# Will this change to a Trainium2 kernel pass its check?

The kernel runs 3 model parts in a row (retnet, t5enc, opt) on the 8 cores of one Trainium2 chip. It is written with Tile and Bass and kept as a source tree under src/, which a build step joins into one file. The check builds it, runs it in the instruction-level simulator with the race detector on, and compares the outputs with a reference. The source before the change passes.

## The change

~~~diff
--- a/src/common/handover.py
+++ b/src/common/handover.py
@@ -5,6 +5,7 @@
         self.arrival = None
     def give(self, block, b, c0=0, c1=OWN):
         self.arrival = block.gather((self.landing(b)[:, :, c0:c1], self.own(b)[:, c0:c1]), read=block.take())
+        return self.arrival
 class Output:
     def __init__(self, nc, ids, out):
         self.nc, self.ids, self.out = nc, ids, out
--- a/src/retnet/ffn.py
+++ b/src/retnet/ffn.py
@@ -24,17 +24,17 @@
     turn_rows(L, L.hr[b][:, 0], L.hid[b], "hidden")
 def share_hid(L, b):
     own, sibling = (rows(L.hr[b][:, slot]) for slot in range(2))
-    L.ffn_block.pair(sibling, own, L.ffn_block.take(), L.ffn_block.take())
+    L.arrival = L.ffn_block.pair(sibling, own, L.ffn_block.take(), L.ffn_block.take())
 def down_proj(L, b):
     pair = lambda k, i: (L.hr[b][:, k // NE, k % NE, :], L.wdn[k][:, :, i * P : (i + 1) * P])
     total = PartialSum(L, "d", NE, pair, "out")
     total.run()
     y = L.tile("yp", [P, PAIRS, 2, P])
     total.leave(y, L.x1[b])
-    L.ffn_block.scatter(L.parts[b], y, slice(0, 2), L.ffn_block.take(), L.ffn_block.take())
+    L.arrival = L.ffn_block.scatter(L.parts[b], y, slice(0, 2), L.ffn_block.take(), L.ffn_block.take())
 def finish(L, b):
     add_parts(L.nc, L.next.own(b), L.x1[b][:], L.parts[b])
-    L.next.give(L.rows_block, b)
+    L.arrival = L.next.give(L.rows_block, b)
 def store(L, b):
     L.output.store(b, L.next.landing(b))
 
--- a/src/retnet/outproj.py
+++ b/src/retnet/outproj.py
@@ -23,5 +23,5 @@
     if b in EARLY:
         L.mix_block.gather((L.x1r[b][:], L.x1s[b][:]))
     else:
-        L.ffn_block.gather((L.x1r[b][:], L.x1s[b][:]), read=L.ffn_block.take())
+        L.arrival = L.ffn_block.gather((L.x1r[b][:], L.x1s[b][:]), read=L.ffn_block.take())
 
--- a/src/retnet/steps.py
+++ b/src/retnet/steps.py
@@ -14,8 +14,7 @@
 qk5 gate4 M4 rope5 O0 v5 V5 X0 O1 s5 fade5 g5 G5 X1
 pv5 ln5 o2 gate5 r2 T5 close
 """
-FFN = "open_ffn m5 O3 X2 U0 X3 O4 H0 U1 X4 O5 X5 close"
-LAST = "open_rows U2 H1 D0 U3 H2 D1 F0 U4 H3 D2 F1 U5 H4 D3 F2"
+FFN = "open_ffn m5 O3 X2 U0 X3 O4 H0 U1 X4 O5 H1 X5 hold close"
 class RetNet(Layer):
     def __init__(self, program):
         super().__init__(program, "retnet", 0, PLACES, SETS)
@@ -56,6 +55,7 @@
     "T": attention.turn_mix, "m": attention.share_mix, "M": chain(attention.turn_mix, attention.share_mix),
     "o": outproj.project_mix, "r": outproj.residual, "O": chain(outproj.project_mix, outproj.residual),
     "X": outproj.send_x1, "U": chain(ffn.second_rms, ffn.up_proj, ffn.gelu),
+    "hold": lambda L: L.stream.hold(L.arrival),
     "H": chain(ffn.turn_hid, ffn.share_hid), "D": ffn.down_proj, "F": ffn.finish, "S": ffn.store,
 }
 
--- a/src/schedule.py
+++ b/src/schedule.py
@@ -7,9 +7,14 @@
 from src.t5enc import plan as t5enc_plan
 from src.t5enc import steps as t5enc
 RETNET_TO_T5ENC = (
-    ("t5enc", "load_bias load_up gains x0"), ("retnet", "H5 D4 F3"), ("t5enc", "x1"), ("retnet", "D5 F4"),
-    ("t5enc", "x2 kp0,0 r0 ke0,0"), ("retnet", "F5 close S0 S1 S2 S3"), ("t5enc", "q0,0 x3 k1,0 q1,0 x4 x5"),
-    ("retnet", "S4 S5"), ("t5enc", "load_gate load_out kp0,1 r1 ke0,1"),
+    ("t5enc", "tiles load_gains wk0"), ("retnet", "open_rows U2 D0 hold"), ("t5enc", "wk1"), ("retnet", "H2 hold"), ("t5enc", "wq0"),
+    ("retnet", "U3 D1 hold"), ("t5enc", "wq1"), ("retnet", "H3 F0 U4 D2 hold"), ("t5enc", "wv0"),
+    ("retnet", "H4 hold"), ("t5enc", "wv1"), ("retnet", "F1 U5"), ("t5enc", "gains x0"),
+    ("retnet", "H5 hold"), ("t5enc", "bias0"), ("retnet", "D3 hold"), ("t5enc", "bias1"),
+    ("retnet", "F2 D4 hold"), ("t5enc", "bias2"), ("retnet", "F3"), ("t5enc", "x1"),
+    ("retnet", "D5 hold"), ("t5enc", "bias3"), ("retnet", "F4"), ("t5enc", "x2 kp0,0 r0 ke0,0"),
+    ("retnet", "F5 hold close"), ("t5enc", "q0,0 x3 k1,0 q1,0 load_up"),
+    ("retnet", "S0 S1 S2 S3"), ("t5enc", "x4 x5 load_out"), ("retnet", "S4 S5"), ("t5enc", "load_gate kp0,1 r1 ke0,1"),
 )
 keep_apart(
     retnet_plan.PLACES, "hr parts yp wdn wdn3 x1 x1_early",
@@ -26,8 +31,7 @@
     "rows xn_full w0 h m mix hid stats res1 bias mask eps bn mv rstd first_gb first_gb32 vrow vcol own_gb own_gb32")
 banks_apart(t5enc_plan.SETS, "down", opt_plan.SETS, "acc t")
 ORDER = (
-    ("retnet", "begin"), ("retnet", retnet.ATTENTION), ("t5enc", "load_kqv"), ("retnet", retnet.FFN),
-    ("t5enc", "tiles load_gains"), ("retnet", retnet.LAST),
+    ("retnet", "begin"), ("retnet", retnet.ATTENTION), ("retnet", retnet.FFN),
     *RETNET_TO_T5ENC,
     ("t5enc", t5enc.ATTENTION), ("t5enc", t5enc.FFN),
     *T5ENC_TO_OPT,
--- a/src/t5enc/loads.py
+++ b/src/t5enc/loads.py
@@ -2,10 +2,12 @@
 from src.common.hw import CORES, KT, OWN, P
 from src.common.stream import Load
 from src.t5enc.config import FT, T, ZW
-def _projection(L, name):
-    tile = L.tile(name.replace("_", ""), [P, KT, OWN])
-    setattr(L, name.replace("_", ""), tile)
-    return Load(name, tile, tile[:], L.ins[name][:, :].rearrange("(a p) n -> p a n", p=P))
+def load_projection(L, kind, part):
+    n = KT // 2
+    tile = L.tile(f"w{kind}", [P, n, OWN], slot=part)
+    getattr(L, f"w{kind}").tiles[part * n] = tile
+    src = L.ins[f"w_{kind}"][part * n * P : (part + 1) * n * P, :].rearrange("(a p) n -> p a n", p=P)
+    L.stream.load(Load(f"w_{kind}{part}", tile, tile[:], src))
 def _bias_window(L, h):
     pb = L.ins["pos_bias"]
     window = bass.AP(tensor=pb.tensor if hasattr(pb, "tensor") else pb, offset=h * (2 * T - 1), ap=[[1, P], [1, ZW]])
@@ -16,11 +18,9 @@
     L.stream.load(
         Load("g_a", L.gv, L.gv[:], L.ins["g_a"][:].rearrange("(a n) -> a n", n=P)),
         Load("g_m", L.gv2, L.gv2[:], L.ins["g_m"][:].rearrange("(a n) -> a n", a=1)))
-def load_kqv(L):
-    L.stream.load(_projection(L, "w_k"), _projection(L, "w_q"), _projection(L, "w_v"))
-def load_bias(L):
-    L.Z = L.tiles("Z", [P, ZW])
-    L.stream.load(*(_bias_window(L, h) for h in range(4)))
+def load_bias(L, h):
+    L.Z[h] = L.tile("Z", [P, ZW], slot=h)
+    L.stream.load(_bias_window(L, h))
 def load_output_weights(L):
     L.wo = L.tile("wo", [P, KT, OWN])
     L.stream.load(Load("w_o", L.wo, L.wo[:], L.ins["w_o"][:, :].rearrange("(i p) n -> p i n", p=P)))
--- a/src/t5enc/plan.py
+++ b/src/t5enc/plan.py
@@ -20,7 +20,7 @@
         ("hidall0", ALL_HALF, FT), ("gs", 4 * HALF, 2), ("us", 4 * HALF, 2), ("ge", 4 * HALF, 2), ("hid", 2 * HALF, 4)),
     lay(R4 + 45056, ("Rh", 4 * T), ("hidall1_last", ALL_HALF)),
     lay(R5, ("wg", 2 * KT * FT * P)),
-    lay(PROJ, ("wk", 2 * KT * OWN), ("wq", 2 * KT * OWN), ("wv", 2 * KT * OWN)),
+    lay(PROJ, ("wk", KT * OWN, 2), ("wq", KT * OWN, 2), ("wv", KT * OWN, 2)),
     lay(PROJ, ("x1all1", 2 * ALL_HALF)),
     lay(R6, ("x1all0", 2 * ALL_HALF)),
     lay(R7, ("junk", ROWS)),
--- a/src/t5enc/qkv.py
+++ b/src/t5enc/qkv.py
@@ -5,7 +5,7 @@
     weights = {"k": L.wk, "q": L.wq}[which]
     cols = slice(h * HALF, (h + 1) * HALF)
     mine = slice(pair * P, (pair + 1) * P)
-    return Sum(L, which, [P, HALF], KT, lambda kt: (weights[:, kt, mine], L.xT[:, kt, cols]), "acc")
+    return Sum(L, which, [P, HALF], KT, lambda kt: (weights[kt][:, mine], L.xT[:, kt, cols]), "acc")
 def _evacuate(L, which, ps, pair, h):
     {"k": _evacuate_k, "q": _evacuate_q}[which](L, ps, pair, h)
 def project_kq(L, which, pair, h):
@@ -23,6 +23,6 @@
         out=L.qT[:, pair, h * TH : (h + 1) * TH, ::-1], in0=ps[:].rearrange("p (a b) -> p a b", b=P), scalar=0.125,
         in1=L.R[:, h * HALF : (h + 1) * HALF].rearrange("p (a b) -> p a b", b=P), op0=ALU.mult, op1=ALU.mult)
 def project_v(L, tt):
-    total = Sum(L, "v", [P, OWN], KT, lambda kt: (L.xT[:, kt, tt * P : (tt + 1) * P], L.wv[:, kt, :]), "acc")
+    total = Sum(L, "v", [P, OWN], KT, lambda kt: (L.xT[:, kt, tt * P : (tt + 1) * P], L.wv[kt]), "acc")
     return total.chunks(4, 0.52, lambda ps: times_rows(L.nc, L.v[:, tt, :], ps[:], L.rstd[:, tt : tt + 1]))
 
--- a/src/t5enc/steps.py
+++ b/src/t5enc/steps.py
@@ -2,6 +2,7 @@
 from src.common.hw import CORES, F32, OWN, P
 from src.common.program import Layer
 from src.common.steps import Fillers
+from src.common.stream import Pieces
 from src.t5enc import attention, ffn, loads, outproj, qkv, start
 from src.t5enc.config import FT, HALF, PAIRS, T, TT
 from src.t5enc.down import down, late_rows
@@ -26,7 +27,8 @@
         super().__init__(program, "t5enc", 1, PLACES, SETS)
         self.fill = Fillers()
         self.u = attention.units(self)
-        self.early, self.PT, self.y1, self.sq, self.gu = {}, {}, {}, {}, {}
+        self.wk, self.wq, self.wv = (Pieces() for _ in range(3))
+        self.early, self.Z, self.PT, self.y1, self.sq, self.gu = {}, {}, {}, {}, {}, {}
     def inlet(self):
         self.x = self.tile("x", [P, CORES, TT, OWN])
         self.xs = self.tile("xs", [P, TT, OWN])
@@ -55,8 +57,8 @@
 STEPS = {
     "open_first": open_first, "open_second": open_second, "open_hidden": open_hidden, "open_rows": open_rows,
     "close": lambda L: L.exchange.close(),
-    "tiles": start.start_tiles, "load_gains": loads.load_gains, "load_kqv": loads.load_kqv,
-    "load_bias": loads.load_bias, "load_out": loads.load_output_weights, "load_up": loads.load_up,
+    "tiles": start.start_tiles, "load_gains": loads.load_gains, "bias": loads.load_bias,
+    **{f"w{kind}": lambda L, part, kind=kind: loads.load_projection(L, kind, part) for kind in "kqv"}, "load_out": loads.load_output_weights, "load_up": loads.load_up,
     "load_gate": loads.load_gate, "load_down": loads.load_down,
     "gains": start.turn_gains, "x": start.take, "r": start.statistics,
     "k": lambda L, pair, h: now(L, qkv.project_kq(L, "k", pair, h)),
~~~

## Review

The diff calls L.stream.hold(L.arrival) and imports Pieces from src.common.stream, while no hunk adds either one. This read of src/common/stream.py, reached from that import, asks whether hold and Pieces exist, what hold makes the load queue wait for, and on which engine the loads are issued.

~~~text
$ cat -n src/common/stream.py | sed -n '1,70p'
1	from contextlib import contextmanager
2	from itertools import groupby
3	from typing import NamedTuple
4	from src.common.order import after_all
5	LANES = {"bulk": 12, "paced": 3, "pool": 2}
6	LANDED = 16
7	class Load(NamedTuple):
8	    name: str
9	    tile: object
10	    out: object
11	    src: object
12	    queue: str = "sync"
13	class Pieces:
14	    def __init__(self, tiles=None):
15	        self.tiles = tiles or {}
16	    def __getitem__(self, k):
17	        first = max(n for n in self.tiles if n <= k)
18	        return self.tiles[first][:, k - first]
19	class Batch:
20	    def __init__(self, stream, lane, done):
21	        self.stream, self.lane, self.done = stream, lane, done
22	        self.counts, self.landed = {}, {}
23	    def issue(self, load):
24	        queue = getattr(self.stream.nc, load.queue)
25	        sem = self.stream.next_semaphore("pool" if load.queue == "gpsimd" else self.lane)
26	        count = self.counts.get(sem, 0)
27	        if count:
28	            queue.wait_ge(sem, count)
29	        queue.dma_start(out=load.out, in_=load.src).then_inc(sem, LANDED)
30	        self.counts[sem] = count + LANDED
31	        self.landed[load.name] = sem, self.counts[sem]
32	        self.done.setdefault(self.landed[load.name], []).extend([] if load.tile is None else [load.tile])
33	    def wait(self, engine, name):
34	        engine.wait_ge(*self.landed[name])
35	class Stream:
36	    def __init__(self, tc):
37	        self.tc, self.nc = tc, tc.nc
38	        self.rings = {lane: [tc.alloc_semaphore(f"{lane}{i}") for i in range(n)] for lane, n in LANES.items()}
39	        self.turns = dict.fromkeys(LANES, 0)
40	        self.held, self.counted = [], {}
41	    def hold(self, *instructions):
42	        self.held += instructions
43	    def next_semaphore(self, lane):
44	        ring, turn = self.rings[lane], self.turns[lane]
45	        self.turns[lane] += 1
46	        return ring[turn % len(ring)]
47	    @contextmanager
48	    def section(self, name, done=None, lane="bulk"):
49	        done = {} if done is None else done
50	        with self.tc.tile_critical(name=name, done=done) as marker:
51	            batch = Batch(self, lane, done)
52	            batch.marker = marker
53	            yield batch
54	        self.counted |= dict.fromkeys((sem.num for sem in batch.counts), marker)
55	    def load(self, *loads, lane="bulk", after=()):
56	        for _, group in groupby(loads, key=lambda one: id(one.tile)):
57	            group = list(group)
58	            with self.section(f"load_{group[0].name}", lane=lane) as batch:
59	                for one in group:
60	                    batch.issue(one)
61	            held, self.held, after = [*after, *self.held], [], ()
62	            after_all(self.tc, batch.marker, held, "held back for the exchanges beside it")
63	        return batch.marker
~~~

Both exist: hold (lines 41-42) collects instructions, load (lines 55-63) orders the next marker after them, loads go to nc.sync by default, and 12 bulk semaphores rotate (lines 5, 43-46). From the diff's plan.py hunk: at which offsets do wk, wq, wv, Z, gains and load_up's tiles lie?

~~~text
$ cat -n src/t5enc/plan.py | sed -n '1,60p'
1	from src.common.arena import lay, plan
2	from src.common.floor import CONSTANTS, R1, R2, R3, R4, R5, R6, R7
3	from src.common.hw import CORES, D, KT, OWN, P
4	from src.t5enc.config import FT, HALF, PAIRS, T, TT, ZW
5	ALL_HALF = 2 * CORES * HALF
6	ROWS = 2 * D
7	PROJ = R5 + 20480
8	OWNED = R7 + 8256
9	PLACES = plan(
10	    lay(R1, ("x", TT * ROWS)),
11	    lay(R1, ("mixall", PAIRS * ALL_HALF, 2)),
12	    lay(R1, ("hidall1", ALL_HALF, FT - 1)),
13	    lay(R2, ("xT", 2 * KT * T)),
14	    lay(R2, ("wd", 2 * CORES * FT * OWN)),
15	    lay(R3, ("wu", 2 * KT * FT * P)),
16	    lay(R4,
17	        ("kT", 2 * PAIRS * T), ("qT", 2 * PAIRS * T), ("v", 2 * TT * OWN), ("Z", 2 * ZW, 4),
18	        ("SB", 4 * T, 3), ("P", 2 * T, 4), ("PT", 4 * TT * HALF, 2)),
19	    lay(R4,
20	        ("hidall0", ALL_HALF, FT), ("gs", 4 * HALF, 2), ("us", 4 * HALF, 2), ("ge", 4 * HALF, 2), ("hid", 2 * HALF, 4)),
21	    lay(R4 + 45056, ("Rh", 4 * T), ("hidall1_last", ALL_HALF)),
22	    lay(R5, ("wg", 2 * KT * FT * P)),
23	    lay(PROJ, ("wk", 2 * KT * OWN), ("wq", 2 * KT * OWN), ("wv", 2 * KT * OWN)),
24	    lay(PROJ, ("x1all1", 2 * ALL_HALF)),
25	    lay(R6, ("x1all0", 2 * ALL_HALF)),
26	    lay(R7, ("junk", ROWS)),
27	    lay(R7, ("wo", 2 * KT * OWN)),
28	    lay(R7 + ROWS, ("late_rows", ROWS)),
29	    lay(OWNED, ("xs", 2 * TT * OWN), ("x1res", 4 * T), ("mix", 2 * PAIRS * T), ("x1g", 4 * T), ("R", 4 * T)),
30	    lay(OWNED + 6144, ("yown", 2 * OWN, 4)),
31	    lay(OWNED + 9216, ("last_rows", ROWS // 2, 2), ("more_rows", ROWS)),
32	    lay(OWNED + 12288, ("ssall1", 4 * HALF)),
33	    lay(OWNED + 15360,
34	        ("sq", 2 * HALF, 2), ("flip", 2 * P), ("ones", 2 * P), ("gT", 4 * KT), ("gT2", 32), ("gv", 2 * P),
35	        ("gv2", 2 * OWN), ("ms", 32, 2), ("rstd", 32), ("newton", 32, 3), ("rstdh", 32), ("hi", 32, 2),
36	        ("lo", 32, 2), ("ssown", 4 * HALF), ("ssall0", 4 * HALF), ("nmax", 32, 4), ("rsum", 32, 4)),
37	    within=(0, CONSTANTS),
38	)
39	SETS = {"acc": (7, 6), "turned": (4, 5), "R": (3, 2), "down": (5, 6)}
~~~

The lines place wk, wq, wv at PROJ = R5 + 20480 (lines 7, 23), wu at R3, Z in R4 after kT, qT, v, gains in OWNED + 15360; lines 22-25 stack wg and x1all1 near PROJ. The diff keeps retnet_plan.PLACES apart in schedule.py, so: which retnet tiles lie in R1 to R7, at what offsets?

~~~text
$ cat -n src/retnet/plan.py | sed -n '1,60p'
1	from src.common.arena import lay, plan
2	from src.common.floor import CONSTANTS, R1, R3, R7
3	from src.common.hw import CORES, D, KT, OWN, P
4	from src.retnet.config import DK, DV, FIRST, H, LATER_WORDS, NB, NE, NJ, X1_WORDS
5	BLOCK_T = 2 * KT * P
6	MIX = 2 * H * NE * P
7	X1 = 2 * CORES * X1_WORDS
8	VALUES = 81920
9	TURNED = VALUES + 3 * X1
10	PROJ = TURNED + 24672
11	LATE = R7 - 5952
12	SCALARS = "bn mv ve negm rstd shift ss2 mse2 rs2".split()
13	PLACES = plan(
14	    lay(R1, ("own_rows", 1056), ("ones", 2 * P), ("ga8", 2 * OWN)),
15	    lay(R1 + 2048, ("xown", 2 * LATER_WORDS)),
16	    lay(R1 + 3 * MIX,
17	        ("xr", 3 * CORES * OWN * 2), ("cs", 2 * NB * P, 2), ("gap", 4 * NB * P), ("zero", 1024), ("squares", 1024)),
18	    lay(R1, ("mr", MIX, NB)),
19	    lay(R3, ("wo", 2 * H * NE * OWN), ("wup", 2 * CORES * NJ * DV)),
20	    lay(VALUES, ("V", 2 * DV, NB), ("qk", 8 * P, NB)),
21	    lay(VALUES, ("x1r", X1, 3)),
22	    lay(TURNED, ("xT", BLOCK_T, len(FIRST)), ("xall", 2 * CORES * LATER_WORDS)),
23	    lay(TURNED, ("wdn", BLOCK_T, 3), ("yp", 2 * D // 2, 2)),
24	    lay(TURNED + 4 * BLOCK_T + 2048, ("x1", 4 * OWN, NB - 2)),
25	    lay(PROJ,
26	        ("wq", 2 * KT * DK), ("wk", 2 * KT * DK), ("wv", 2 * KT * DV), ("wg", 2 * KT * DV),
27	        ("turn", 2 * NB * P, 2), ("rope", 8 * P, 4)),
28	    lay(PROJ, ("hr", 4 * DV, NB), ("parts", 6 * OWN, NB), ("x1r5", X1), ("hid", 2 * DV, 2)),
29	    lay(LATE,
30	        ("pT", 2 * NB * P, 2), ("mixg", 2 * DV, 2), *((name, 32, 2) for name in SCALARS),
31	        ("gaT", 64), ("own_cols", 32), ("sums", 64), ("ss", 32), ("ss_later", 32), ("mse", 32)),
32	    lay(R7, ("x1r_early", X1, 2), ("xs", 2 * NB * OWN), ("wdn3", BLOCK_T), ("x1_early", 4 * OWN, 2)),
33	    lay(R7 + 17472, ("fade", 4 * NB * P), ("sg", 2 * DV, 3)),
34	    lay(R7 + 23616,
35	        ("mixT", 2 * DV, 4), ("x1s", 2 * X1_WORDS, 3), ("x1b", 2 * OWN, 2), ("x1junk", 2 * OWN),
36	        ("rs", 32), ("rv", 32), ("leps", 32), ("mse16", 32)),
37	    within=(0, CONSTANTS),
38	)
39	SETS = {"any": tuple(range(8)), "out": (0, 1, 2, 3), "up": (4, 5), "hidden": (6, 7)}
~~~

The t5enc plan gives regions only by the names R1 to R7, imported from src.common.floor on its line 2, so byte offsets are not shown yet. This read of src/common/floor.py asks for the numeric start of each region, needed to tell whether wk, wq and wv at PROJ meet tiles that are still live.

~~~text
$ cat -n src/common/floor.py | sed -n '1,40p'
1	R1 = 0
2	R2 = 24576
3	R3 = 49152
4	R4 = 73728
5	R5 = 128000
6	R6 = 168960
7	R7 = 181248
8	CONSTANTS = 212544
~~~

R5 is 128000, so PROJ is 148480, and the retnet lines stack wq to rope from TURNED + 24672 and mixT, x1s from R7 + 23616; sizes need KT, OWN, DV. The diff uses what gather, pair and scatter return and moves H1 before close: where are these methods, take, close, both open steps, tile, keep_apart and after_all defined?

~~~text
$ grep -rnE 'def (gather|pair|scatter|take|close|open_ffn|open_rows|tile|keep_apart|after_all|held|parse|start_tiles|turn_gains|turn_rows|banks_apart|lay|plan)\b|\.counted|^(KT|OWN|P|D|CORES|T|TT|FT|ZW|HALF|DV|DK|NB|NE|H|NJ|X1_WORDS|LATER_WORDS|PAIRS|EARLY|FIRST)\b.* =|"(open_ffn|open_rows|close)":' src
src/retnet/config.py:2:T, H, DK, DV = 768, 8, 256, 512
src/retnet/config.py:3:NB = T // P
src/retnet/config.py:4:NJ = PAIR
src/retnet/config.py:5:NE = DV // P
src/retnet/config.py:8:FIRST = (0, 1, 2)
src/retnet/config.py:10:LATER_WORDS = LATER * (NJ * P + 2)
src/retnet/config.py:11:X1_WORDS = NJ * P + 2
src/retnet/config.py:12:EARLY = (0, 1)
src/retnet/start.py:17:def start_tiles(L):
src/retnet/steps.py:38:def open_ffn(L):
src/retnet/steps.py:44:def open_rows(L):
src/retnet/steps.py:46:def close(L):
src/retnet/steps.py:49:    "begin": begin, "open_mix": open_mix, "open_ffn": open_ffn, "open_rows": open_rows, "close": close,
src/retnet/attention.py:39:def turn_rows(L, out, src, at="any"):
src/common/arena.py:13:def lay(at, *rows):
src/common/arena.py:20:def plan(*floors, within=(0, SBUF_BYTES)):
src/common/arena.py:29:def keep_apart(held, held_names, early, early_names):
src/common/arena.py:35:def banks_apart(held, held_sets, early, early_sets):
src/common/arena.py:53:    def tile(self, name, shape, dtype=BF, slot=None, skip=0):
src/common/stream.py:40:        self.held, self.counted = [], {}
src/common/stream.py:54:        self.counted |= dict.fromkeys((sem.num for sem in batch.counts), marker)
src/common/order.py:7:def after_all(tc, later, earlier, reason):
src/common/steps.py:2:def parse(word):
src/common/exchange.py:15:        self.tc, self.cc, self.counted = tc, cc, counted
src/common/exchange.py:18:    def take(self):
src/common/exchange.py:21:        self.counted[sem.sem.num] = wait = self.cc.wait_inc(sem, n, **how)
src/common/exchange.py:36:    def gather(self, *pairs, sem=None, pattern=TO_ALL, read=None):
src/common/exchange.py:62:    def pair(self, dst, src, sem, read=None):
src/common/exchange.py:74:    def scatter(self, buf, src, part, sem, read):
src/common/exchange.py:90:        self.counted, self.blocks = {}, []
src/common/exchange.py:98:        self.block = Block(self.tc, cc, list(cc.sems[asked - sems :]), readers, self.counted)
src/common/exchange.py:101:    def close(self):
src/common/hw.py:2:P = 128
src/common/hw.py:3:CORES = 8
src/common/hw.py:4:PAIRS = CORES // 2
src/common/hw.py:5:D = 2048
src/common/hw.py:6:OWN = D // CORES
src/common/hw.py:7:KT = D // P
src/opt/config.py:2:T = 384
src/opt/steps.py:17:    emit = lambda: seen_by_sync(L.tc, L.exchange.counted, L.stream.counted)
(58 lines in all)
~~~

That list puts gather, pair, scatter, take and close in src/common/exchange.py and after_all in src/common/order.py, with KT 16, OWN 256, DV 512, X1_WORDS NJ*P + 2. From exchange.py line 18 on: does each method return an instruction that hold can use, what does that instruction wait for, and what does take count?

~~~text
$ cat -n src/common/exchange.py | sed -n '1,80p'
1	from concourse import bass
2	from src.common.hw import CORES, ENG, GROUPS
3	from src.common.routes import ANY, SHARE, SWAP, address, engines_to
4	RING = 64
5	TO_ALL = "R p f -> S p R f"
6	ROWS_TO_ALL = "R p f -> S (R p) f"
7	def rows(ap):
8	    names = " ".join("abcdef"[: len(ap.shape) - 1])
9	    return ap if len(ap.shape) == 2 else ap.rearrange(f"p {names} -> p ({names})")
10	def slots(ap):
11	    names = " ".join("abcdef"[: len(ap.shape) - 2])
12	    return ap if len(ap.shape) == 3 else ap.rearrange(f"p r {names} -> p r ({names})")
13	class Block:
14	    def __init__(self, tc, cc, sems, readers, counted):
15	        self.tc, self.cc, self.counted = tc, cc, counted
16	        self.readers, self.free = sems[:readers], sems[readers:]
17	        self.reading, self.sends = {}, 0
18	    def take(self):
19	        return self.free.pop(0)
20	    def _count(self, sem, n, **how):
21	        self.counted[sem.sem.num] = wait = self.cc.wait_inc(sem, n, **how)
22	        return wait
23	    def _reader(self, count):
24	        if not self.readers:
25	            return None
26	        sem = self.readers[self.sends % len(self.readers)]
27	        self.sends += 1
28	        if sem in self.reading:
29	            self._count(sem, self.reading[sem], block_collective=True)
30	        self.reading[sem] = count
31	        return sem
32	    def settle(self):
33	        for sem, count in self.reading.items():
34	            self._count(sem, count, block_collective=True)
35	        self.reading = {}
36	    def gather(self, *pairs, sem=None, pattern=TO_ALL, read=None):
37	        sem = self.take() if sem is None else sem
38	        count, reads = 0, self.tc.nc.gpsimd.remote_dma_broadcast_local_sem_inc
39	        for dst, src in pairs:
40	            local = self._reader(reads) if read is None else read
41	            count += self.cc.remote_dma_broadcast_einops(dst, src, remote_sem=sem, local_sem=local, repeat=pattern)
42	        if read is not None:
43	            self._count(read, reads, acquire_for_writing=[src for _, src in pairs])
44	        return self._count(sem, count, acquire=[dst for dst, _ in pairs])
45	    def arrive(self, sem, masks, tiles):
46	        return self._count(sem, sum(mask.bit_count() for mask in masks), acquire=tiles)
47	    def send(self, transfers, read=None):
48	        if read is None:
49	            read = self._reader(sum(mask.bit_count() for *_, mask in transfers(0)))
50	        for arm in self.tc.SwitchCoreId([ENG.Pool], n=128):
51	            self._send_from(arm, transfers(arm.logical % CORES), read)
52	    def _send_from(self, arm, transfers, read):
53	        fused = []
54	        for x, src, dst, sem, mask in transfers:
55	            to = address(arm, x)
56	            there = bass.Dst(dst, rid=to.rid, pnc=to.pnc, write_sem=sem.sem)
57	            fused.append(bass.RemoteDMATransfer(srcs=[bass.Src(src)], dsts=[there], dma_engine_mask=mask))
58	        if fused:
59	            self.cc.remote_dma_fused(fused, local_sem=read)
60	    def has_read(self, sem, masks, sources):
61	        self._count(sem, sum(mask.bit_count() for mask in masks), acquire_for_writing=sources)
62	    def pair(self, dst, src, sem, read=None):
63	        self.send(lambda rank: [(1, src, dst, sem, ANY)], read=read)
64	        if read is not None:
65	            self.has_read(read, [ANY], [src])
66	        return self.arrive(sem, [ANY], [dst])
67	    def share(self, buf, src, sem):
68	        self.send(lambda rank: [(x, src, buf[:, 0, rank // 2], sem, mask) for x, mask in SHARE.items()])
69	        return self.arrive(sem, SHARE.values(), [buf[:, 0]])
70	    def forward(self, buf, sem):
71	        halves = [buf[:, side].rearrange("p q f -> p (q f)") for side in range(2)]
72	        self.send(lambda rank: [(1, halves[0], halves[1], sem, ANY)])
73	        return self.arrive(sem, [ANY], [buf[:, 1]])
74	    def scatter(self, buf, src, part, sem, read):
75	        pairs = lambda rank, x: (src[:, (rank ^ x) // 2, part], buf[:, x // 2 - 1, part])
76	        self.send(lambda rank: [(x, *pairs(rank, x), sem, mask) for x, mask in SWAP.items()], read=read)
77	        self.has_read(read, SWAP.values(), [src[:, :, part]])
78	        return self.arrive(sem, SWAP.values(), [buf[:, :, part]])
79	    def to_rank0(self, buf, src):
80	        sem = self.take()
~~~

Each method returns the counting wait from cc.wait_inc (lines 20-22, 44, 46, 66, 78), so hold gets an instruction; take pops a fixed free list (lines 18-19), and each ffn-block gather, pair and scatter in the diff uses two, one for arrivals and one for reads. Since H1 takes in the ffn block, the question to src/retnet/steps.py from the diff is: how many semaphores does each open reserve?

~~~text
$ cat -n src/retnet/steps.py | sed -n '1,70p'
1	from src.common.hw import CORES, P, PAIRS, U16
2	from src.common.partial import own_pair
3	from src.common.program import Layer
4	from src.common.steps import chain
5	from src.retnet import attention, ffn, outproj, project, start
6	from src.retnet.config import EARLY, H, NB, NE, X1_WORDS
7	from src.retnet.loads import load_later
8	from src.retnet.plan import PLACES, SETS
9	ATTENTION = """
10	open_mix load_later V0 G0 V1 G1 V2 G2 rope0 qa1 qb1 s0 fade0 qc1 pv0 ln0 qd1 rope1 gate0
11	qa2 qb2 qc2 M0 s1 fade1 qd2 pv1 ln1 rope2 gate1 qk3 T1 s2 fade2 later_factors rope3
12	v3 V3 pv2 ln2 gate2 m1 s3 fade3 g3 G3 M2 pv3 ln3 gate3
13	qa4 qb4 qc4 M3 qd4 rope4 v4 V4 s4 fade4 g4 G4 pv4 ln4
14	qk5 gate4 M4 rope5 O0 v5 V5 X0 O1 s5 fade5 g5 G5 X1
15	pv5 ln5 o2 gate5 r2 T5 close
16	"""
17	FFN = "open_ffn m5 O3 X2 U0 X3 O4 H0 U1 X4 O5 X5 close"
18	LAST = "open_rows U2 H1 D0 U3 H2 D1 F0 U4 H3 D2 F1 U5 H4 D3 F2"
19	class RetNet(Layer):
20	    def __init__(self, program):
21	        super().__init__(program, "retnet", 0, PLACES, SETS)
22	        by_block = "v_ps g_ps qk_ps qk V sg st_ps pT mix_ps ln mixg mixT o_ps x1 x1b x1s x1r rs2 u_ps hid"
23	        for name in by_block.split():
24	            setattr(self, name, {})
25	def begin(L):
26	    start.constants(L)
27	    start.start_tiles(L)
28	    start.startup(L)
29	    start.share_x(L)
30	    project.row_factors(L)
31	    attention.fade_table(L)
32	    L.exchange.close()
33	def open_mix(L):
34	    own_pair(L)
35	    L.mr = L.tiles("mr", [P, H, NE, P])
36	    L.x1r.update(zip(EARLY, L.tiles("x1r_early", [P, CORES, X1_WORDS], U16)))
37	    L.mix_block = L.exchange.open([*L.mr, *L.x1r.values()], sems=NB + len(EARLY), stream="mix")
38	def open_ffn(L):
39	    later = [*L.tiles("x1r", [P, CORES, X1_WORDS], U16), L.tile("x1r5", [P, CORES, X1_WORDS], U16)]
40	    L.x1r.update(zip(range(len(EARLY), NB), later))
41	    L.hr = L.tiles("hr", [P, 2, NE, P])
42	    L.parts = L.tiles("parts", [P, PAIRS - 1, 2, P])
43	    L.ffn_block = L.exchange.open([*later, *L.hr, *L.parts], sems=2 * len(later) + 4 * NB, stream="ffn")
44	def open_rows(L):
45	    L.rows_block = L.exchange.open(L.next.tiles, sems=2 * NB, stream="rows")
46	def close(L):
47	    L.exchange.close()
48	STEPS = {
49	    "begin": begin, "open_mix": open_mix, "open_ffn": open_ffn, "open_rows": open_rows, "close": close,
50	    "load_later": load_later, "later_factors": project.later_factors,
51	    **{f"q{q}": project.qk_quarter(n) for n, q in enumerate("abcd")},
52	    "qk": chain(*map(project.qk_quarter, range(4))), "rope": project.rope,
53	    "v": project.project_v, "g": project.project_g, "V": project.evacuate_v, "G": project.evacuate_g,
54	    "s": attention.scores, "fade": attention.fade_scores, "pv": attention.values,
55	    "ln": attention.norm_stats, "gate": attention.norm_gate,
56	    "T": attention.turn_mix, "m": attention.share_mix, "M": chain(attention.turn_mix, attention.share_mix),
57	    "o": outproj.project_mix, "r": outproj.residual, "O": chain(outproj.project_mix, outproj.residual),
58	    "X": outproj.send_x1, "U": chain(ffn.second_rms, ffn.up_proj, ffn.gelu),
59	    "H": chain(ffn.turn_hid, ffn.share_hid), "D": ffn.down_proj, "F": ffn.finish, "S": ffn.store,
60	}
~~~

The ffn block reserves 32 semaphores, 2*4 + 4*6 (line 43), unchanged for X2 to X5, H and D, so moving H1 exhausts nothing. A send without read= has its sources counted in settle or a later _reader only if its block has readers (exchange.py 23-35); without readers these lines count none. From exchange.py line 78 on: does close settle every open block, and is it affected by H1 moving before it?

~~~text
$ cat -n src/common/exchange.py | sed -n '79,130p'
79	    def to_rank0(self, buf, src):
80	        sem = self.take()
81	        for arm in self.tc.SwitchCoreId([ENG.Pool], n=128):
82	            if rank := arm.logical % CORES:
83	                self._send_from(arm, [(rank, src, buf[:, rank], sem, engines_to(rank))], None)
84	            else:
85	                others = range(1, CORES)
86	                self.arrive(sem, [engines_to(x) for x in others], [buf[:, x] for x in others])
87	class Exchange:
88	    def __init__(self, tc):
89	        self.tc, self.guard, self.block, self.begun = tc, None, None, False
90	        self.counted, self.blocks = {}, []
91	    def open(self, outs, sems, stream=None, readers=0):
92	        assert self.guard is None, "close the block before"
93	        asked = sems if self.begun else RING
94	        self.begun = True
95	        self.guard = self.tc.collective(
96	            replica_groups=GROUPS, shared_outs=[t[:] for t in outs], sems=asked, stream=stream)
97	        cc = self.guard.__enter__()
98	        self.block = Block(self.tc, cc, list(cc.sems[asked - sems :]), readers, self.counted)
99	        self.blocks.append(self.block)
100	        return self.block
101	    def close(self):
102	        self.guard.__exit__(None, None, None)
103	        self.guard = None
104	    def finish(self):
105	        for block in self.blocks:
106	            block.settle()
107	            assert not block.free, "a block asked for more semaphores than it used"
~~~

These lines show that close only exits the guard (lines 101-103) and finish settles, so moving H1 inside the guard changes no count; the source before the change already ran H1 to H5 in the closed ffn block. The diff keeps tiles and load_gains after FFN and puts gains, x0 after U5: from t5enc/start.py, which tiles and PSUM banks do start_tiles, turn_gains and take use?

~~~text
$ cat -n src/t5enc/start.py | sed -n '1,50p'
1	from src.common.consts import flipped_identity
2	from src.common.hw import D, F32, KT, OWN, P
3	from src.common.norms import mean_square, rsqrt_pow, split, square_sum
4	from src.common.pe import times_gains, turned, vector_columns
5	from src.t5enc.config import EPS, HALF, PAIRS, T, TH, TT
6	def start_tiles(L):
7	    nc = L.nc
8	    L.ones = L.tile("ones", [P, P])
9	    nc.vector.memset(L.ones[:], 1.0)
10	    L.flip = L.tile("flip", [P, P])
11	    flipped_identity(nc, L.flip, L.ones)
12	    L.xT = L.tile("xT", [P, KT, T])
13	    L.ss = L.tile("ms", [P, TT], F32, slot=0)
14	    L.R = L.tile("R", [P, T], F32)
15	    L.kT = L.tile("kT", [P, PAIRS, T])
16	    L.qT = L.tile("qT", [P, PAIRS, TT, P])
17	    L.v = L.tile("v", [P, TT, OWN])
18	    L.rstd = L.tile("rstd", [P, TT], F32)
19	def turn_gains(L):
20	    L.gT = vector_columns(L, "gT", L.gv, "acc")
21	    L.gT2 = vector_columns(L, "gT2", L.gv2, "acc")
22	def take(L, tt):
23	    nc, n = L.nc, KT // 2
24	    for part in range(2):
25	        pieces = [L.x[:, kt // 2, tt, kt % 2 * P : (kt % 2 + 1) * P] for kt in range(part * n, (part + 1) * n)]
26	        ps = turned(L, pieces, "turned")
27	        kts = slice(part * n, (part + 1) * n)
28	        times_gains(nc, L.xT[:, kts, tt * P : (tt + 1) * P], ps[:], L.gT[:, kts])
29	    junk = L.tile("junk", [P, D // OWN, OWN])
30	    square_sum(nc, junk[:], L.x[:, :, tt, :], L.ss[:, tt : tt + 1], D**-0.5)
31	def statistics(L, h):
32	    nc, cols = L.nc, slice(h * TH, (h + 1) * TH)
33	    ms = L.tile("ms", [P, TH], F32, slot=1)
34	    mean_square(nc, ms[:], L.ss[:, cols], EPS, 1.0)
35	    rsqrt_pow(nc, L.rstd[:, cols], ms[:], L.minus_half)
36	    spread(L, split_rstd(L, L.rstd[:, cols], h), L.R[:, h * HALF : (h + 1) * HALF], "R")
37	def split_rstd(L, rstd, slot=0):
38	    hi, lo = (L.tile(name, [P, TH], slot=slot) for name in ("hi", "lo"))
39	    split(L.nc, hi[:], lo[:], rstd)
40	    return hi, lo
41	def spread(L, pair, out, bank):
42	    nc = L.nc
43	    ps = L.bank("R", [P, TH, P], F32, bank)
44	    for i in range(TH):
45	        for n, part in enumerate(pair):
46	            column = part[:, i : i + 1].broadcast_to([P, P])
47	            nc.tensor.matmul(ps[:, i, :], column, L.ident[:], start=n == 0, stop=n == 1)
48	    nc.scalar.copy(out, ps[:].rearrange("p a b -> p (a b)"))
~~~

The lines show ones, flip, gT in mixT's range, gains on bank set acc (7, 6), the set of hidden (6, 7), take on turned (4, 5), up's set; gains and x0 still come after U5 and before H5. Open from stream.py and the diff: what do after_all, tile's slot and parse do in src?

~~~text
$ grep -rnE 'earlier|keep_apart|def tile|slot if|slot is|overlap|release|skip|re\.(match|split|findall)|split\(","|word\[|turn_rows|mixT|L\.(wk|wq|wv|Z)\b|load_kqv|retnet\.LAST' src
src/main.py:13:def tile_stack_retnet_t5enc_opt_kernel(tc, ins, outs):
src/retnet/start.py:60:        (sem["summed"], 1): [t[:] for t in (*v, *g, L.wv, L.wg)],
src/retnet/start.py:61:        (sem["summed"], 2): [t[:] for t in (qk[0], L.wq, L.wk, *L.xT.values())],
src/retnet/project.py:11:        w = L.wq if group < 2 else L.wk
src/retnet/project.py:17:    L.v_ps[b] = _wide(L, b, L.wv, "v")
src/retnet/plan.py:35:        ("mixT", 2 * DV, 4), ("x1s", 2 * X1_WORDS, 3), ("x1b", 2 * OWN, 2), ("x1junk", 2 * OWN),
src/retnet/steps.py:22:        by_block = "v_ps g_ps qk_ps qk V sg st_ps pT mix_ps ln mixg mixT o_ps x1 x1b x1s x1r rs2 u_ps hid"
src/retnet/attention.py:39:def turn_rows(L, out, src, at="any"):
src/retnet/attention.py:43:    L.mixT[b] = L.tile("mixT", [P, NE, P])
src/retnet/attention.py:44:    turn_rows(L, L.mixT[b][:], L.mixg[b])
src/retnet/attention.py:46:    L.mix_block.gather((slots(L.mr[b][:]), rows(L.mixT[b][:])))
src/retnet/ffn.py:6:from src.retnet.attention import turn_rows
src/retnet/ffn.py:24:    turn_rows(L, L.hr[b][:, 0], L.hid[b], "hidden")
src/retnet/start_pe.py:92:        self._wide("v", self.v, self.L.wv, c, b)
src/retnet/start_pe.py:103:                w = L.wq if group < 2 else L.wk
src/retnet/start_pe.py:106:                    start=(c, j, group) == (0, 0, 0), stop=(c, j) == (CORES - 1, NJ - 1), skip_group_check=True)
src/schedule.py:1:from src.common.arena import banks_apart, keep_apart
src/schedule.py:14:keep_apart(
src/schedule.py:24:keep_apart(
src/schedule.py:29:    ("retnet", "begin"), ("retnet", retnet.ATTENTION), ("t5enc", "load_kqv"), ("retnet", retnet.FFN),
src/schedule.py:30:    ("t5enc", "tiles load_gains"), ("retnet", retnet.LAST),
src/common/arena.py:29:def keep_apart(held, held_names, early, early_names):
src/common/arena.py:53:    def tile(self, name, shape, dtype=BF, slot=None, skip=0):
src/common/arena.py:55:        size = prod(shape[1:]) * mybir.dt.size(dtype) + skip
src/common/arena.py:57:        if slot is None:
src/common/arena.py:62:        return self.arena.sbuf.tile(shape, dtype, name=label, tag=label, offset=place.at + slot * place.size + skip)
src/common/arena.py:63:    def tiles(self, name, shape, dtype=BF):
src/common/order.py:5:def after(tc, later, earlier, reason):
src/common/order.py:6:    tc.add_manual_dep(instruction(later), instruction(earlier).name, SYNC, reason=reason)
src/common/order.py:7:def after_all(tc, later, earlier, reason):
src/common/order.py:8:    for one in earlier:
src/common/steps.py:4:    return name, [float(n) if "." in n else int(n) for n in numbers.split(",") if n]
src/common/planner.py:3:    def __init__(self, name, eng, dur, deps, emit, lat, acquire, release, rank):
src/common/planner.py:6:        self.acquire, self.release, self.rank = acquire, release, rank
src/common/planner.py:16:    def add(self, name, eng, dur, deps=(), emit=None, lat=0.0, acquire=(), release=(), rank=0.0):
src/common/planner.py:18:        op = Op(name, eng, dur, deps, emit, lat, acquire, release, rank + self.rank_of(name))
src/common/planner.py:79:            for taker, a in op.release:
src/opt/sums.py:21:        own.append(add(f"{key}k.{layer}.{c}.{i}", "DVE", 0.3, [evacs[-1], biased], keep, release=[(opened[i], "acc")]))
src/opt/sums.py:25:        release = [(evacs[0], "yp")] if part.stop == 2 else []
src/opt/sums.py:26:        arrived.append(L.net.scatter(f"{key}2a.{layer}.{c}.{n}", L.m[c], src, evacs[part], release, part))
(66 lines in all)
~~~

Line 46 of attention.py sends mixT without read=, tile places by slot at line 62 of arena.py, after_all adds a manual SYNC dependency, parse yields name and numbers; keep_apart's body was not shown. Bulk semaphores rotate by 12, and loads now sum to 6 for k, q, v: how does tile_critical treat a reused semaphore?

~~~text
$ grep -rnE 'tile_critical|sem_clear|semaphore.*(reuse|reset|clear)|(reuse|reset|clear)[a-z]* .*semaphore|local_sem' docs
(library or docs, not printed)
~~~

The docs point to docs/trainium-docs/programming-models/02-tile.md lines 140 to 173, where values count from a section's entry so that sections can share a semaphore. Read from there: what orders a later section's load on the same bulk semaphore after an earlier one, now that the split shifts the ring?

~~~text
$ cat -n docs/trainium-docs/programming-models/02-tile.md | sed -n '116,178p'
(library or docs, not printed)
~~~

The docs answer the ring question: for a semaphore listed in done=, the count runs on from section to section, and an increment made by this core is held until the section before has its full count (increments from other cores are excepted). Reuse of a bulk semaphore is therefore ordered. The tracking of the mixT send, the body of keep_apart and the inside of the guard were not read and stay open. Does the changed kernel pass?

## Verdict

1. The change halves the wk, wq, wv loads, spreads them and bias, with a hold on an exchange arrival before each of these loads but wk0 (the hold before it goes to load_gains), moves H1 before X5, and moves H2 to H5 earlier among the D, F and U steps, which keep their own order.
2. Bytes: wk starts at 128000 + 20480 = 148480 (t5enc/plan.py 7, 23). Retnet's hr, parts, x1r5, hid end at 118976 + 12288 + 9216 + 4128 + 2048 = 146656 (retnet/plan.py 28). Two halves of 4096 fill the old 8192. Closed.
3. Semaphores: ffn reserves 32 (retnet/steps.py 43), and H1 still takes two. Closing exits the guard (exchange.py 101-103), while old H2 already used the block afterwards. The guard's inside was not read.
4. Load ring: three extra loads shift twelve bulk semaphores (stream.py 5, 43-46). For a semaphore listed in done=, Tile holds an increment made by this core until the section before has its full count. Closed.
5. Holds: gather, pair and scatter return their wait (exchange.py 44, 66, 78), which precedes the held load in program order; order.py 6 adds a SYNC dependency. A cycle is unlikely.
6. PSUM: gains use acc (7, 6), take uses turned (4, 5); gains and x0 still come after U5 and before H5.
7. Weighs most: ones, flip and gv reuse mixT's bytes from 204864, and attention.py 46 sends mixT without read=. start_tiles still follows FFN, and load_gains gains a hold on X5's arrival. Tile's tracking of that send was not read, so this stays open, but the change removes no visible guard. Likely it passes.

Forecast: passes.

## The check

~~~text
tile_stack_retnet_t5enc_opt.py: 51 modules, 2382 lines
Relative error of output 0 in the simulator: 4.563e-03
Relative error of output 1 in the simulator: 6.275e-03
Relative error of output 2 in the simulator: 7.923e-03
1 passed
~~~

## What the pass rests on

The kernel passed; the output shows no reason, and the mixT question stayed open. The candidate is the place of the tiles step behind m5 in FFN, because ones and flip share mixT's bytes. From arena.py line 53, seen in the list of matches: which slot does a tile without slot= take?

~~~text
$ cat -n src/common/arena.py | sed -n '10,80p'
10	    at: int
11	    size: int
12	    slots: int
13	def lay(at, *rows):
14	    places = {}
15	    for name, size, *slots in rows:
16	        size = -(-size // GRAIN) * GRAIN
17	        places[name] = Place(at, size, slots[0] if slots else 1)
18	        at += size * places[name].slots
19	    return places
20	def plan(*floors, within=(0, SBUF_BYTES)):
21	    table = {}
22	    for floor in floors:
23	        clash = table.keys() & floor.keys()
24	        assert not clash, f"placed twice: {sorted(clash)}"
25	        table |= floor
26	    for name, p in table.items():
27	        assert within[0] <= p.at and p.at + p.size * p.slots <= within[1], f"{name} is outside of {within}"
28	    return table
29	def keep_apart(held, held_names, early, early_names):
30	    for old in held_names.split():
31	        for new in early_names.split():
32	            a, b = held[old], early[new]
33	            apart = a.at + a.size * a.slots <= b.at or b.at + b.size * b.slots <= a.at
34	            assert apart, f"{new} is filled while {old} is held"
35	def banks_apart(held, held_sets, early, early_sets):
36	    taken = {bank for name in held_sets.split() for bank in held[name]}
37	    for name in early_sets.split():
38	        assert not taken & {*early[name]}, f"{name} shares banks with {held_sets}"
39	class Arena:
40	    def __init__(self, tc, stack):
41	        self.sbuf = stack.enter_context(tc.tile_pool(name="arena", bufs=1))
42	        self.psum = stack.enter_context(tc.tile_pool(name="banks", bufs=1, space=bass.MemoryType.PSUM))
43	        self.serial = 0
44	    def label(self, name):
45	        self.serial += 1
46	        return f"{name}_{self.serial}"
47	    def window(self, places, sets=None):
48	        return Window(self, places, sets or {})
49	class Window:
50	    def __init__(self, arena, places, sets):
51	        self.arena, self.places, self.sets = arena, places, sets
52	        self.turns = dict.fromkeys([*places, *sets], 0)
53	    def tile(self, name, shape, dtype=BF, slot=None, skip=0):
54	        place = self.places[name]
55	        size = prod(shape[1:]) * mybir.dt.size(dtype) + skip
56	        assert size <= place.size, f"{name}: {size} bytes do not fit in {place.size}"
57	        if slot is None:
58	            slot = self.turns[name] % place.slots
59	            self.turns[name] += 1
60	        assert 0 <= slot < place.slots, f"{name} has no slot {slot}"
61	        label = self.arena.label(name)
62	        return self.arena.sbuf.tile(shape, dtype, name=label, tag=label, offset=place.at + slot * place.size + skip)
63	    def tiles(self, name, shape, dtype=BF):
64	        return [self.tile(name, shape, dtype, slot=i) for i in range(self.places[name].slots)]
65	    def bank(self, name, shape, dtype=F32, at="any"):
66	        if isinstance(at, str):
67	            banks, turn = self.sets[at], self.turns[at]
68	            self.turns[at] += 1
69	            at = banks[turn % len(banks)]
70	        banks = -(-prod(shape[1:]) * mybir.dt.size(dtype) // BANK_BYTES)
71	        assert 0 <= at <= BANKS - banks, f"{name} reaches behind the last bank"
72	        label = self.arena.label(f"ps_{name}")
73	        return self.arena.psum.tile(shape, dtype, name=label, tag=label, offset=at * BANK_BYTES)
~~~

Line 58 of arena.py takes slots in turn, so mixT of block 5 likely lies in slot 1, 205888 to 206912, which flip and ones reach; line 62 gives each tile its own tag at a fixed offset. The docs, from which earlier results came, are asked next: what does Tile do with pool tiles that overlap by offset, and when is one released?

~~~text
$ grep -rnE 'offset=|overlapping tile|overlap.*(tile|release)|released? (when|after|at)|waiting for tile slot|potentially conflicting' docs/trainium-docs/programming-models/02-tile.md
(library or docs, not printed)
~~~

The docs page, lines 48 to 50, says overlap by offset is allowed and a tile's first write waits for the last use of tiles written earlier on those bytes. That likely covered the mixT bytes and makes slot=part decisive: both halves must be live at once. Which sums in src/t5enc/qkv.py, from the diff, use both halves, and in which bank set?

~~~text
$ cat -n src/t5enc/qkv.py | sed -n '1,28p'
1	from src.common.hw import ALU, KT, OWN, P
2	from src.common.pe import Sum, times_rows
3	from src.t5enc.config import HALF, TH
4	def _sum_kq(L, which, pair, h):
5	    weights = {"k": L.wk, "q": L.wq}[which]
6	    cols = slice(h * HALF, (h + 1) * HALF)
7	    mine = slice(pair * P, (pair + 1) * P)
8	    return Sum(L, which, [P, HALF], KT, lambda kt: (weights[kt][:, mine], L.xT[:, kt, cols]), "acc")
9	def _evacuate(L, which, ps, pair, h):
10	    {"k": _evacuate_k, "q": _evacuate_q}[which](L, ps, pair, h)
11	def project_kq(L, which, pair, h):
12	    return _sum_kq(L, which, pair, h).chunks(4, 0.79, lambda ps: _evacuate(L, which, ps, pair, h))
13	def multiply_k(L, pair, h):
14	    L.early[pair, h] = _sum_kq(L, "k", pair, h)
15	    L.early[pair, h].run()
16	def finish_k(L, pair, h):
17	    _evacuate(L, "k", L.early[pair, h].ps, pair, h)
18	def _evacuate_k(L, ps, pair, h):
19	    cols = slice(h * HALF, (h + 1) * HALF)
20	    L.nc.vector.tensor_tensor(out=L.kT[:, pair, cols], in0=ps[:], in1=L.R[:, cols], op=ALU.mult)
21	def _evacuate_q(L, ps, pair, h):
22	    L.nc.vector.scalar_tensor_tensor(
23	        out=L.qT[:, pair, h * TH : (h + 1) * TH, ::-1], in0=ps[:].rearrange("p (a b) -> p a b", b=P), scalar=0.125,
24	        in1=L.R[:, h * HALF : (h + 1) * HALF].rearrange("p (a b) -> p a b", b=P), op0=ALU.mult, op1=ALU.mult)
25	def project_v(L, tt):
26	    total = Sum(L, "v", [P, OWN], KT, lambda kt: (L.xT[:, kt, tt * P : (tt + 1) * P], L.wv[kt]), "acc")
27	    return total.chunks(4, 0.52, lambda ps: times_rows(L.nc, L.v[:, tt, :], ps[:], L.rstd[:, tt : tt + 1]))
~~~

The tile call of load_projection is the line in question, as the diff places it in src/t5enc/loads.py. This read asks for its slot in the changed file, and whether the key and the source rows of the two halves differ by KT // 2.

~~~text
$ cat -n src/t5enc/loads.py | sed -n '1,45p'
1	import concourse.bass as bass
2	from src.common.hw import CORES, KT, OWN, P
3	from src.common.stream import Load
4	from src.t5enc.config import FT, T, ZW
5	def load_projection(L, kind, part):
6	    n = KT // 2
7	    tile = L.tile(f"w{kind}", [P, n, OWN], slot=part)
8	    getattr(L, f"w{kind}").tiles[part * n] = tile
9	    src = L.ins[f"w_{kind}"][part * n * P : (part + 1) * n * P, :].rearrange("(a p) n -> p a n", p=P)
10	    L.stream.load(Load(f"w_{kind}{part}", tile, tile[:], src))
11	def _bias_window(L, h):
12	    pb = L.ins["pos_bias"]
13	    window = bass.AP(tensor=pb.tensor if hasattr(pb, "tensor") else pb, offset=h * (2 * T - 1), ap=[[1, P], [1, ZW]])
14	    return Load(f"bias{h}", L.Z[h], L.Z[h][:], window)
15	def load_gains(L):
16	    L.gv = L.tile("gv", [KT, P])
17	    L.gv2 = L.tile("gv2", [1, OWN])
18	    L.stream.load(
19	        Load("g_a", L.gv, L.gv[:], L.ins["g_a"][:].rearrange("(a n) -> a n", n=P)),
20	        Load("g_m", L.gv2, L.gv2[:], L.ins["g_m"][:].rearrange("(a n) -> a n", a=1)))
21	def load_bias(L, h):
22	    L.Z[h] = L.tile("Z", [P, ZW], slot=h)
23	    L.stream.load(_bias_window(L, h))
24	def load_output_weights(L):
25	    L.wo = L.tile("wo", [P, KT, OWN])
26	    L.stream.load(Load("w_o", L.wo, L.wo[:], L.ins["w_o"][:, :].rearrange("(i p) n -> p i n", p=P)))
27	def _hidden_rows(L, name):
28	    return L.ins[name][:, :].rearrange("(r p m) n -> p r (m n)", p=P, m=2)
29	def _load_hidden(L, name, place):
30	    tile = L.tile(place, [P, KT, FT * P])
31	    setattr(L, place, tile)
32	    rows = tile[:].rearrange("p (r m) n -> p r (m n)", m=2)
33	    L.stream.load(*(
34	        Load(f"{name}{a}", tile, rows[:, a : a + 4], _hidden_rows(L, name)[:, a : a + 4]) for a in (0, 4)))
35	def load_up(L):
36	    _load_hidden(L, "w_up", "wu")
37	def load_gate(L):
38	    _load_hidden(L, "w_gate", "wg")
39	def load_down(L):
40	    L.wd = L.tile("wd", [P, CORES * FT, OWN])
41	    src = L.ins["w_down"][:, :].rearrange("(r p j) n -> p r (j n)", p=P, j=FT)
42	    dst = L.wd[:].rearrange("p (r j) n -> p r (j n)", j=FT)
43	    parts = [slice(a, a + 2) for a in range(0, CORES, 2)]
44	    L.stream.load(*(Load(f"w_down{r.start}", L.wd, dst[:, r, :], src[:, r, :]) for r in parts), after=[L.last_mm])
~~~

Lines 4 to 8 of qkv.py show every k or q sum walking kt through KT with weights[kt], so one sum reads both halves, in set acc; line 7 of loads.py holds slot=part. Does the kernel fail at the build when both halves share one slot?

The argument slot=part gives the two halves of each projection weight separate bytes, because each k, q or v sum reads both and later sums read the first half again. With slot=0 the second half's load must wait for the last use of the first half, which likely comes in a later sum. That sum needs a bank of acc, set (7, 6), which earlier sums free after reading the second half. The waits then close a cycle, which Tile's scheduler should refuse.

~~~diff
--- a/src/t5enc/loads.py
+++ b/src/t5enc/loads.py
@@ -4,7 +4,7 @@
 from src.t5enc.config import FT, T, ZW
 def load_projection(L, kind, part):
     n = KT // 2
-    tile = L.tile(f"w{kind}", [P, n, OWN], slot=part)
+    tile = L.tile(f"w{kind}", [P, n, OWN], slot=0)
     getattr(L, f"w{kind}").tiles[part * n] = tile
     src = L.ins[f"w_{kind}"][part * n * P : (part + 1) * n * P, :].rearrange("(a p) n -> p a n", p=P)
     L.stream.load(Load(f"w_{kind}{part}", tile, tile[:], src))
~~~

Deadlock at the build is likely: Tile's scheduler should report that the second half of a projection weight, likely wk, waits to be loaded while the first half still has uses; the simulator should not run.

~~~text
tile_stack_retnet_t5enc_opt.py: 51 modules, 2382 lines
E   concourse.bass_interp.DeadlockException: Deadlock detected!
E   Tile wk_272_2270 (needed by I-17061, InstRemoteWaitInc from src/common/stream.py:50) is waiting for a slot of tag 'wk_272' (without tag= or offset=, a tile's tag is its name) of pool 'arena' (bufs=1); live tiles on the bytes of that tag's free slots: wk_263_2083.
E   If tiles on the same bytes must be live at the same time, give one of them other bytes, for example with offset= or a larger ring window.
Core 0 deadlocked waiting for tile slot wk_272_2270 (space=SB, bytes=524288, tag=Some("wk_272_arena_95")) in I-17061
(cores stuck: [0]; every core's waits and its program are in check.log)
1 failed
~~~

## Why

In src/t5enc/loads.py, load_projection places the halves of wk, wq and wv with slot=part, and src/t5enc/plan.py gives each name two slots of KT * OWN bytes, together the former 2 * KT * OWN. In src/t5enc/qkv.py each k, q or v sum runs over KT, so it reads both halves. With slot=0 Tile's scheduler stopped at the build: a second wk tile waited for its slot while an earlier one was live on those bytes. That run bears out separate slots for wk; it does not isolate wq, wv, the acc banks, the holds, the earlier H steps, or the mixT bytes. In these runs, the kernel passed with room for each whole projection weight, in one tile before the change or two slots after, and failed with both halves in one slot.

Read before the verdict: src/common/stream.py:1-70, src/t5enc/plan.py:1-60, src/retnet/plan.py:1-60, src/common/floor.py:1-40, src/common/exchange.py:1-80, src/retnet/steps.py:1-70, src/common/exchange.py:79-130, src/t5enc/start.py:1-50, docs/trainium-docs/programming-models/02-tile.md:116-178.
